# Will this change to a Trainium2 kernel pass its check?

The kernel runs 3 model parts in a row (switch, bloom560, glmedge) on the 8 cores of one Trainium2 chip. It is written with Tile and Bass and kept as a source tree under src/, which a build step joins into one file. The check builds it, runs it in the instruction-level simulator with the race detector on, and compares the outputs with a reference. The source before the change passes.

## The change

~~~diff
--- a/src/bloom/attend.py
+++ b/src/bloom/attend.py
@@ -23,8 +23,8 @@
     def unit(i, head):
         part, first, width = slice(head * 64, head * 64 + 64), 896 - i * P, (i + 1) * P
         return Unit(b["q"][i // 4][part, i % 4 * P:(i % 4 + 1) * P], lambda n, w: b["k"][n][part, 0:w],
-                    lambda j: b["v"][j // 4][:, j % 4, part], b["bias"][:, head, first:first + width], width, head)
-    steps = [Step([unit(i, 0), unit(i, 1)], flip(n), finish(ORDER[n - 3:n + 1]) if n % 4 == 3 else None)
+                    lambda j: b["v"][j // 4][:, j % 4, part], b["bias"][:, head, first:first + width])
+    steps = [Step((unit(i, 0), unit(i, 1)), (i + 1) * P, flip(n), finish(ORDER[n - 3:n + 1]) if n % 4 == 3 else None)
              for n, i in enumerate(ORDER)]
     Pipeline(env, "bl", steps).run(extra)
 def swap(env, b):
--- a/src/bloom/qkv.py
+++ b/src/bloom/qkv.py
@@ -48,7 +48,7 @@
                 env.w.open("bl.qkv", mm)
             if not last:
                 p.values(part, n)
-    def copy(n):
-        evacuate(env, b["v"][n][:], p.vs[n][:], "dve")
+    def copy(n, on):
+        evacuate(env, b["v"][n][:], p.vs[n][:], on)
     return two_turns(lambda n: p.values(PARTS - 1, n), copy)
 
--- a/src/common/arena.py
+++ b/src/common/arena.py
@@ -4,7 +4,7 @@
 from src.common.kinds import BF16, F32, P
 SBUF_BYTES = 212_863 // 32 * 32
 SIZE = {"bf16": 2, "f32": 4, "i32": 4}
-BANKS = {"wide": (0, 2, 2), "mid": (4, 1, 2), "low": (6, 1, 2)}
+BANKS = {"wide": (0, 2, 2), "quad": (0, 1, 4), "mid": (4, 1, 2), "low": (6, 1, 2)}
 BANK_BYTES = 2048
 @dataclass
 class Slot:
--- a/src/common/attention.py
+++ b/src/common/attention.py
@@ -2,108 +2,121 @@
 from typing import Any, Callable
 from src.common.kinds import ACT, ALU, BF16, F32, P, bcast
 HEAD = 64
+PART = 512
 @dataclass
 class Unit:
     q: Any
     k: Callable
     v: Callable
     bias: Any
+@dataclass
+class Step:
+    units: tuple
     width: int
-    place: int = 0
-class Step:
-    def __init__(self, units, flip: Callable, finish: Callable = None):
-        self.units, self.flip, self.finish = units, flip, finish
-        self.out = self.total = None
+    flip: Callable
+    finish: Callable = None
+    def parts(self):
+        return [(n, min(PART, self.width - n * PART)) for n in range(-(-self.width // PART))]
 class Pipeline:
     def __init__(self, env, layer, steps):
         self.env, self.nc, self.layer, self.steps = env, env.nc, layer, steps
-        self.units = [(step, unit) for step in steps for unit in step.units]
-        self.s_ps, self.p, self.t_ps, self.pt = {}, {}, {}, {}
+        self.s_ps, self.p, self.total, self.t_ps, self.pt, self.out = {}, {}, {}, {}, {}, {}
     def sb(self, name):
         return self.env.sb(f"{self.layer}_at_{name}")
-    def scores(self, i):
-        unit = self.units[i][1]
-        ps = self.s_ps[i] = self.env.ps("wide", [P, 1024], F32)
-        self.nc.tensor.matmul(ps[:, 0:512], lhsT=self.env.consts.ident[:], rhs=self.env.consts.warm[:], start=True,
-                              stop=True)
-        for n in range(0, unit.width, 512):
-            w = min(512, unit.width - n)
-            mm = self.nc.tensor.matmul(ps[:, n:n + w], lhsT=unit.q, rhs=unit.k(n // 512, w), start=True, stop=True)
-            if i == n == 0:
-                self.env.w.open(f"{self.layer}.attn", mm)
-    def softmax(self, i):
-        step, unit = self.units[i]
-        w, s, top = unit.width, self.sb("s"), self.sb("top")
-        self.nc.vector.tensor_tensor_reduce(out=s[:, :w], in0=self.s_ps.pop(i)[:, :w], in1=unit.bias, scale=-1.0,
-                                            scalar=3.0e38, op0=ALU.add, op1=ALU.min, accum_out=top[:])
-        if step.total is None:
-            step.total = self.sb("sum")
-        p = self.p[i] = self.sb("p")
-        self.nc.scalar.activation(out=p[:, :w], in_=s[:, :w], func=ACT.Exp, bias=top[:], scale=-1.0,
-                                  accum_out=step.total[:, unit.place:unit.place + 1])
+    def idle(self, bank):
+        consts = self.env.consts
+        self.nc.tensor.matmul(bank[:], lhsT=consts.ident[:], rhs=consts.warm[:], start=True, stop=True)
+    def scores(self, i, n):
+        step = self.steps[i]
+        if n >= len(step.parts()):
+            return
+        w = step.parts()[n][1]
+        banks = [self.env.ps("quad", [P, PART], F32) for _ in step.units]
+        self.s_ps[i, n] = banks
+        for bank in banks if n == 0 else banks[:1]:
+            self.idle(bank)
+        for unit, bank in zip(step.units, banks):
+            mm = self.nc.tensor.matmul(bank[:, :w], lhsT=unit.q, rhs=unit.k(n, w), start=True, stop=True)
+        if i == n == 0:
+            self.env.w.open(f"{self.layer}.attn", mm)
+    def minimum(self, i):
+        step = self.steps[i]
+        s, tops = [self.sb("s") for _ in step.units], [3.0e38, 3.0e38]
+        for n, w in step.parts():
+            banks = self.s_ps.pop((i, n))
+            for u, unit in enumerate(step.units):
+                at, top = slice(n * PART, n * PART + w), self.sb("top")
+                self.nc.vector.tensor_tensor_reduce(
+                    out=s[u][:, at], in0=banks[u][:, :w], in1=unit.bias[:, at], scale=-1.0, scalar=tops[u],
+                    op0=ALU.add, op1=ALU.min, accum_out=top[:])
+                tops[u] = top[:]
+        return s, tops
+    def exp(self, i, s, tops):
+        w = self.steps[i].width
+        self.total[i] = self.sb("sum")
+        for u in range(2):
+            p = self.p[i, u] = self.sb("p")
+            self.nc.scalar.activation(out=p[:, :w], in_=s[u][:, :w], func=ACT.Exp, bias=tops[u], scale=-1.0,
+                                      accum_out=self.total[i][:, u:u + 1])
     def flip(self, i):
-        p = self.p.pop(i)
-        ps = self.t_ps[i] = self.env.ps("mid", [P, 8, P], BF16)
-        for j in range(self.units[i][1].width // P):
-            self.nc.tensor.transpose(ps[:, j, :], p[:, j * P:(j + 1) * P], self.env.consts.ident[:])
-    def cut(self, i):
-        tiles = self.units[i][1].width // P
-        return tiles if tiles < 4 else (tiles + 1) // 2
+        for u in range(2):
+            p = self.p.pop((i, u))
+            ps = self.t_ps[i, u] = self.env.ps("mid", [P, 8, P], BF16)
+            for j in range(self.steps[i].width // P):
+                self.nc.tensor.transpose(ps[:, j, :], p[:, j * P:(j + 1) * P], self.env.consts.ident[:])
     def copy(self, i, on):
-        tiles, cut = self.units[i][1].width // P, self.cut(i)
-        if on == "act":
-            self.pt[i] = self.sb("pt")
-            if cut < tiles:
-                self.nc.scalar.copy(out=self.pt[i][:, cut:tiles, :], in_=self.t_ps[i][:, cut:tiles, :])
-        else:
-            self.nc.vector.tensor_copy(out=self.pt[i][:, :cut, :], in_=self.t_ps.pop(i)[:, :cut, :])
+        tiles = self.steps[i].width // P
+        cut = tiles if tiles < 4 else (tiles + 1) // 2
+        for u in range(2):
+            if on == "act":
+                self.pt[i, u] = self.sb("pt")
+                if cut < tiles:
+                    self.nc.scalar.copy(out=self.pt[i, u][:, cut:tiles, :], in_=self.t_ps[i, u][:, cut:tiles, :])
+            else:
+                self.nc.vector.tensor_copy(out=self.pt[i, u][:, :cut, :], in_=self.t_ps.pop((i, u))[:, :cut, :])
     def values(self, i):
-        step, unit = self.units[i]
-        if step.out is None:
-            step.out = self.env.ps("low", [P, len(step.units), HEAD], F32)
-        pt, tiles = self.pt.pop(i), unit.width // P
-        for j in range(tiles):
-            self.nc.tensor.matmul(step.out[:, unit.place, :], lhsT=pt[:, j, :], rhs=unit.v(j), start=j == 0,
-                                  stop=j == tiles - 1)
-    def last_of_step(self, i):
-        return 0 <= i < len(self.units) and self.units[i][0].units[-1] is self.units[i][1]
+        step, tiles = self.steps[i], self.steps[i].width // P
+        out = self.out[i] = self.env.ps("low", [P, 2, HEAD], F32)
+        for u, unit in enumerate(step.units):
+            pt = self.pt.pop((i, u))
+            for j in range(tiles):
+                self.nc.tensor.matmul(out[:, u, :], lhsT=pt[:, j, :], rhs=unit.v(j), start=j == 0, stop=j == tiles - 1)
     def scale(self, i):
-        step, n = self.units[i][0], len(self.units[i][0].units)
-        inv = self.sb("inv")
-        self.nc.vector.reciprocal(out=inv[:, :n], in_=step.total[:, :n])
-        step.mix = self.sb("mix")
-        self.nc.vector.tensor_tensor(out=step.mix[:, :n * HEAD].rearrange("p (n c) -> p n c", n=n), in0=step.out[:],
-                                     in1=bcast(inv[:, :n], HEAD), op=ALU.mult)
-    def end(self, i):
-        step = self.units[i][0]
+        inv, mix = self.sb("inv"), self.sb("mix")
+        self.nc.vector.reciprocal(out=inv[:], in_=self.total.pop(i)[:])
+        self.nc.vector.tensor_tensor(out=mix[:].rearrange("p (n c) -> p n c", n=2), in0=self.out.pop(i)[:],
+                                     in1=bcast(inv[:], HEAD), op=ALU.mult)
+        return mix
+    def end(self, i, mix):
+        step = self.steps[i]
         if self.bank is None:
             self.bank = self.env.ps("low", [P, 4, P], F32)
-        step.flip(self.bank, step.mix)
+        step.flip(self.bank, mix)
         if step.finish:
             step.finish(self.bank)
             self.bank = None
     def run(self, extra):
-        n, self.bank = len(self.units), None
-        self.scores(0)
-        for i in range(n + 5):
+        n, self.bank = len(self.steps), None
+        for half in range(2):
+            self.scores(0, half)
+        for i in range(n + 2):
+            if 2 <= i:
+                self.values(i - 2)
+            if 1 <= i <= n:
+                self.flip(i - 1)
+                self.copy(i - 1, "act")
+            low = self.minimum(i) if i < n else None
             if i + 1 < n:
-                self.scores(i + 1)
-            if i < n:
-                self.softmax(i)
+                self.scores(i + 1, 0)
             if i < len(extra):
                 extra[i]()
-            if 3 <= i < n + 3:
-                self.values(i - 3)
+            if low:
+                self.exp(i, *low)
+            if i + 1 < n:
+                self.scores(i + 1, 1)
+            mix = self.scale(i - 2) if 2 <= i else None
             if 1 <= i <= n:
-                self.flip(i - 1)
-            if self.last_of_step(i - 3):
-                self.scale(i - 3)
-            if 1 <= i <= n:
-                self.copy(i - 1, "act")
-            if 2 <= i <= n:
-                self.copy(i - 2, "dve")
-            if i == n:
-                self.copy(n - 1, "dve")
-            if self.last_of_step(i - 4):
-                self.end(i - 4)
+                self.copy(i - 1, "dve")
+            if mix is not None:
+                self.end(i - 2, mix)
 
--- a/src/common/linear.py
+++ b/src/common/linear.py
@@ -14,7 +14,7 @@
         product(ps, n)
         each(ps, n)
 def two_turns(product, copy):
-    return [lambda: product(0), lambda: (copy(0), product(1)), lambda: copy(1)]
+    return [lambda: (product(0), product(1)), lambda: (copy(0, "dve"), copy(1, "act"))]
 def evacuate(env, out, in_, on, scale=None, bias=None):
     nc = env.nc
     if on == "act":
--- a/src/common/plan.py
+++ b/src/common/plan.py
@@ -19,12 +19,12 @@
 def attention_slots(layer):
     stage = f"{layer}.attn"
     return [
-        Slot(f"{layer}_at_s", (1024,), stage, stage, "f32", bufs=3),
-        Slot(f"{layer}_at_p", (1024,), stage, stage, bufs=3),
-        Slot(f"{layer}_at_pt", (8, 128), stage, stage, bufs=3),
-        Slot(f"{layer}_at_top", (1,), stage, stage, "f32", bufs=4),
+        Slot(f"{layer}_at_s", (1024,), stage, stage, "f32", bufs=4),
+        Slot(f"{layer}_at_p", (1024,), stage, stage, bufs=4),
+        Slot(f"{layer}_at_pt", (8, 128), stage, stage, bufs=4),
+        Slot(f"{layer}_at_top", (1,), stage, stage, "f32", bufs=8),
         Slot(f"{layer}_at_sum", (2,), stage, stage, "f32", bufs=4),
-        Slot(f"{layer}_at_inv", (2,), stage, stage, "f32", bufs=4),
+        Slot(f"{layer}_at_inv", (2,), stage, stage, "f32", bufs=2),
         Slot(f"{layer}_at_mix", (128,), stage, stage, bufs=2),
     ]
 
--- a/src/switch/attend.py
+++ b/src/switch/attend.py
@@ -8,25 +8,26 @@
 def attend(env, t, extra):
     nc = env.nc
     mix_t = t["mix_t"]
-    def flip(i):
+    def flip(tiles):
         def end(bank, mix):
-            width = 128 if i < 4 else 64
-            nc.tensor.matmul(bank[0:width, i % 4, :], lhsT=mix[:, 0:width], rhs=env.consts.mirror[:], start=i % 4 == 0,
-                             stop=i % 4 == 3, skip_group_check=True)
+            width = 128 if len(tiles) == 1 else 64
+            for n, i in enumerate(tiles):
+                nc.tensor.matmul(bank[0:width, i % 4, :], lhsT=mix[:, n * 64:n * 64 + width], rhs=env.consts.mirror[:],
+                                 start=i % 4 == 0, stop=i % 4 == 3, skip_group_check=True)
         return end
-    def finish(i):
+    def finish(last):
         def end(bank):
-            nc.vector.tensor_copy(out=mix_t[0:64, i - 3:i + 1, :], in_=bank[0:64, :, :])
-            if i == 3:
+            nc.vector.tensor_copy(out=mix_t[0:64, last - 3:last + 1, :], in_=bank[0:64, :, :])
+            if last == 3:
                 nc.vector.tensor_copy(out=mix_t[64:128, bass.ds(env.half * 4, 4), :], in_=bank[64:128, :, :])
-        return end
+        return end if last % 4 == 3 else None
     def unit(i, head):
         part, place = slice(head * 64, head * 64 + 64), slice(i * P, (i + 1) * P)
         q, bias, first = ((t["q"], t["bias_a"], 896), (t["qb"], t["bias_b"], 384))[head]
         return Unit(q[part, place], lambda n, w: t["k"][n][part, 0:w], lambda j: t["v"][:, j, part],
-                    bias[:, first - P * i:first - P * i + 1024], 1024, head)
-    steps = [Step([unit(i, head) for head in range(2 if i < 4 else 1)], flip(i), finish(i) if i % 4 == 3 else None)
-             for i in range(8)]
+                    bias[:, first - P * i:first - P * i + 1024])
+    steps = [Step((unit(i, 0), unit(i, 1)), 1024, flip([i]), finish(i)) for i in range(4)]
+    steps += [Step((unit(i, 0), unit(i + 1, 0)), 1024, flip([i, i + 1]), finish(i + 1)) for i in (4, 6)]
     Pipeline(env, "sw", steps).run(extra)
 def swap(env, t):
     t["mix_in"] = env.sb("sw_mix_in")
--- a/src/switch/qkv.py
+++ b/src/switch/qkv.py
@@ -58,7 +58,7 @@
         for j in range(4):
             at = slice((4 * n + j) * P, (4 * n + j + 1) * P)
             accumulate(env, banks[n][:, j, :], ((ht[:, k, at], t["wv"][:, k, :]) for k in range(KD)))
-    def copy(n):
-        evacuate(env, t["v"][:, 4 * n:4 * n + 4, :], banks[n][:], "dve")
+    def copy(n, on):
+        evacuate(env, t["v"][:, 4 * n:4 * n + 4, :], banks[n][:], on)
     return two_turns(product, copy)
 
~~~

## Review

Nothing has been printed yet beyond the diff, which rewrites the attention pipeline and adds a PSUM kind named quad. Which files does src/ hold, and what names are available for following the memory and the orders?

~~~text
$ wc -l src/*
    1 src/NAME
   32 src/bloom/attend.py
   11 src/bloom/config.py
   60 src/bloom/inputs.py
   69 src/bloom/mlp.py
   49 src/bloom/norm.py
   43 src/bloom/plan.py
   25 src/bloom/project.py
   53 src/bloom/qkv.py
  206 src/build.py
   64 src/common/arena.py
  108 src/common/attention.py
   40 src/common/consts.py
   36 src/common/env.py
   76 src/common/exchange.py
   15 src/common/kinds.py
   32 src/common/linear.py
   17 src/common/norms.py
    5 src/common/order.py
   58 src/common/pipe.py
   29 src/common/plan.py
   18 src/common/routes.py
   41 src/common/stream.py
    7 src/common/transpose.py
   29 src/common/vectors.py
    9 src/glm/config.py
   18 src/glm/down.py
   14 src/glm/fold.py
   34 src/glm/hidden.py
   10 src/glm/inputs.py
   16 src/glm/output.py
   21 src/glm/plan.py
   14 src/glm/prep.py
   15 src/main.py
  108 src/schedule.py
   33 src/switch/attend.py
   16 src/switch/combine.py
   14 src/switch/config.py
   73 src/switch/experts.py
   43 src/switch/inputs.py
   55 src/switch/plan.py
   21 src/switch/project.py
   63 src/switch/qkv.py
   53 src/switch/route.py
 1754 total
~~~

The listing shows 44 files, among them src/common/arena.py, where the change adds the quad kind from bank 0 on. How does the arena place SBUF slots and PSUM banks, and what happens when two kinds cover the same banks?

~~~text
$ cat -n src/common/arena.py | sed -n '1,64p'
1	from dataclasses import dataclass
2	from math import prod
3	from concourse import mybir
4	from src.common.kinds import BF16, F32, P
5	SBUF_BYTES = 212_863 // 32 * 32
6	SIZE = {"bf16": 2, "f32": 4, "i32": 4}
7	BANKS = {"wide": (0, 2, 2), "mid": (4, 1, 2), "low": (6, 1, 2)}
8	BANK_BYTES = 2048
9	@dataclass
10	class Slot:
11	    name: str
12	    shape: tuple
13	    first: str
14	    last: str
15	    dtype: str = "bf16"
16	    bufs: int = 1
17	    parts: int = P
18	    @property
19	    def bytes(self):
20	        return -(-prod(self.shape) * SIZE[self.dtype] // 32) * 32
21	def place(slots, order):
22	    at = {stage: i for i, stage in enumerate(order)}
23	    spans = {s.name: (at[s.first], at[s.last]) for s in slots}
24	    assert len(spans) == len(slots), "two slots have one name"
25	    placed, offsets = [], {}
26	    for s in sorted(slots, key=lambda s: (spans[s.name][0] - spans[s.name][1], -s.bytes * s.bufs)):
27	        a, b = spans[s.name]
28	        taken = sorted((o, o + n) for o, n, c, d in placed if c <= b and a <= d)
29	        off = 0
30	        for lo, hi in taken:
31	            if off + s.bytes * s.bufs <= lo:
32	                break
33	            off = max(off, hi)
34	        assert off + s.bytes * s.bufs <= SBUF_BYTES, f"{s.name}: {off} + {s.bytes * s.bufs} bytes do not fit"
35	        placed.append((off, s.bytes * s.bufs, a, b))
36	        offsets[s.name] = off
37	    return offsets
38	class Arena:
39	    def __init__(self, env, slots, order):
40	        self.slots = {s.name: s for s in slots}
41	        self.offsets = place(slots, order)
42	        self.types = {"bf16": BF16, "f32": F32, "i32": mybir.dt.int32}
43	        self.pool = env.stack.enter_context(env.tc.tile_pool(name="arena", bufs=1))
44	        self.banks = env.stack.enter_context(env.tc.psum_pool(name="banks", bufs=1))
45	        self.order, self.now, self.count = list(order), 0, 0
46	    def enter(self, stage):
47	        self.now += 1
48	        assert self.order[self.now - 1] == stage, f"stage {stage} is out of order"
49	    def sbuf(self, name):
50	        s = self.slots[name]
51	        now = self.order[self.now - 1]
52	        live = self.order[self.order.index(s.first):self.order.index(s.last) + 1]
53	        assert now in live, f"{name} lives in {live}, not in {now}"
54	        self.count += 1
55	        return self.pool.tile(
56	            [s.parts, *s.shape], self.types[s.dtype], name=f"{name}_{self.count}", tag=name, bufs=s.bufs,
57	            offset=self.offsets[name])
58	    def psum(self, name, shape, dtype):
59	        first, banks, bufs = BANKS[name]
60	        self.count += 1
61	        assert prod(shape[1:]) * (4 if dtype == F32 else 2) <= banks * BANK_BYTES
62	        return self.banks.tile(
63	            shape, dtype, name=f"{name}_{self.count}", tag=name, bufs=bufs, offset=first * BANK_BYTES,
64	            padded_shape=[P, banks * BANK_BYTES // (4 if dtype == F32 else 2)] if len(shape) == 2 else None)
~~~

Arena line 62 gives tiles a fixed offset per kind, with the kind as tag, so quad and wide share bytes from bank 0 under two tags. The listing gave src/common/attention.py 108 lines. What does the old pipeline file look like, so that order of issue per engine can be compared with the change?

~~~text
$ cat -n src/common/attention.py | sed -n '1,80p'
1	from dataclasses import dataclass
2	from typing import Any, Callable
3	from src.common.kinds import ACT, ALU, BF16, F32, P, bcast
4	HEAD = 64
5	@dataclass
6	class Unit:
7	    q: Any
8	    k: Callable
9	    v: Callable
10	    bias: Any
11	    width: int
12	    place: int = 0
13	class Step:
14	    def __init__(self, units, flip: Callable, finish: Callable = None):
15	        self.units, self.flip, self.finish = units, flip, finish
16	        self.out = self.total = None
17	class Pipeline:
18	    def __init__(self, env, layer, steps):
19	        self.env, self.nc, self.layer, self.steps = env, env.nc, layer, steps
20	        self.units = [(step, unit) for step in steps for unit in step.units]
21	        self.s_ps, self.p, self.t_ps, self.pt = {}, {}, {}, {}
22	    def sb(self, name):
23	        return self.env.sb(f"{self.layer}_at_{name}")
24	    def scores(self, i):
25	        unit = self.units[i][1]
26	        ps = self.s_ps[i] = self.env.ps("wide", [P, 1024], F32)
27	        self.nc.tensor.matmul(ps[:, 0:512], lhsT=self.env.consts.ident[:], rhs=self.env.consts.warm[:], start=True,
28	                              stop=True)
29	        for n in range(0, unit.width, 512):
30	            w = min(512, unit.width - n)
31	            mm = self.nc.tensor.matmul(ps[:, n:n + w], lhsT=unit.q, rhs=unit.k(n // 512, w), start=True, stop=True)
32	            if i == n == 0:
33	                self.env.w.open(f"{self.layer}.attn", mm)
34	    def softmax(self, i):
35	        step, unit = self.units[i]
36	        w, s, top = unit.width, self.sb("s"), self.sb("top")
37	        self.nc.vector.tensor_tensor_reduce(out=s[:, :w], in0=self.s_ps.pop(i)[:, :w], in1=unit.bias, scale=-1.0,
38	                                            scalar=3.0e38, op0=ALU.add, op1=ALU.min, accum_out=top[:])
39	        if step.total is None:
40	            step.total = self.sb("sum")
41	        p = self.p[i] = self.sb("p")
42	        self.nc.scalar.activation(out=p[:, :w], in_=s[:, :w], func=ACT.Exp, bias=top[:], scale=-1.0,
43	                                  accum_out=step.total[:, unit.place:unit.place + 1])
44	    def flip(self, i):
45	        p = self.p.pop(i)
46	        ps = self.t_ps[i] = self.env.ps("mid", [P, 8, P], BF16)
47	        for j in range(self.units[i][1].width // P):
48	            self.nc.tensor.transpose(ps[:, j, :], p[:, j * P:(j + 1) * P], self.env.consts.ident[:])
49	    def cut(self, i):
50	        tiles = self.units[i][1].width // P
51	        return tiles if tiles < 4 else (tiles + 1) // 2
52	    def copy(self, i, on):
53	        tiles, cut = self.units[i][1].width // P, self.cut(i)
54	        if on == "act":
55	            self.pt[i] = self.sb("pt")
56	            if cut < tiles:
57	                self.nc.scalar.copy(out=self.pt[i][:, cut:tiles, :], in_=self.t_ps[i][:, cut:tiles, :])
58	        else:
59	            self.nc.vector.tensor_copy(out=self.pt[i][:, :cut, :], in_=self.t_ps.pop(i)[:, :cut, :])
60	    def values(self, i):
61	        step, unit = self.units[i]
62	        if step.out is None:
63	            step.out = self.env.ps("low", [P, len(step.units), HEAD], F32)
64	        pt, tiles = self.pt.pop(i), unit.width // P
65	        for j in range(tiles):
66	            self.nc.tensor.matmul(step.out[:, unit.place, :], lhsT=pt[:, j, :], rhs=unit.v(j), start=j == 0,
67	                                  stop=j == tiles - 1)
68	    def last_of_step(self, i):
69	        return 0 <= i < len(self.units) and self.units[i][0].units[-1] is self.units[i][1]
70	    def scale(self, i):
71	        step, n = self.units[i][0], len(self.units[i][0].units)
72	        inv = self.sb("inv")
73	        self.nc.vector.reciprocal(out=inv[:, :n], in_=step.total[:, :n])
74	        step.mix = self.sb("mix")
75	        self.nc.vector.tensor_tensor(out=step.mix[:, :n * HEAD].rearrange("p (n c) -> p n c", n=n), in0=step.out[:],
76	                                     in1=bcast(inv[:, :n], HEAD), op=ALU.mult)
77	    def end(self, i):
78	        step = self.units[i][0]
79	        if self.bank is None:
80	            self.bank = self.env.ps("low", [P, 4, P], F32)
~~~

Attention line 80 opens the low bank inside end, and the read stopped there. In which order did the old run method issue scores, softmax, values, flip, scale, copy, end and the extra calls?

~~~text
$ cat -n src/common/attention.py | sed -n '77,108p'
77	    def end(self, i):
78	        step = self.units[i][0]
79	        if self.bank is None:
80	            self.bank = self.env.ps("low", [P, 4, P], F32)
81	        step.flip(self.bank, step.mix)
82	        if step.finish:
83	            step.finish(self.bank)
84	            self.bank = None
85	    def run(self, extra):
86	        n, self.bank = len(self.units), None
87	        self.scores(0)
88	        for i in range(n + 5):
89	            if i + 1 < n:
90	                self.scores(i + 1)
91	            if i < n:
92	                self.softmax(i)
93	            if i < len(extra):
94	                extra[i]()
95	            if 3 <= i < n + 3:
96	                self.values(i - 3)
97	            if 1 <= i <= n:
98	                self.flip(i - 1)
99	            if self.last_of_step(i - 3):
100	                self.scale(i - 3)
101	            if 1 <= i <= n:
102	                self.copy(i - 1, "act")
103	            if 2 <= i <= n:
104	                self.copy(i - 2, "dve")
105	            if i == n:
106	                self.copy(n - 1, "dve")
107	            if self.last_of_step(i - 4):
108	                self.end(i - 4)
~~~

Old run line 93 calls extra before flip at line 98, while the changed run flips first at turn 1. Arena line 7 lists the kinds wide, mid and low, and quad joins wide at bank 0. Which places in src/ take PSUM tiles, and so may hold a wide or low tile while attention runs?

~~~text
$ grep -rnE '\.ps\(|two_turns|evacuate\(|banks\(' src
src/bloom/norm.py:33:        evacuate(env, b["ht"][:, half * 3:half * 3 + 3, :], flipped[half][:], on)
src/bloom/norm.py:48:            evacuate(env, out[:, k, :], flipped[:, i, :], "dve" if half else "act", scale=gain[:, k:k + 1],
src/bloom/inputs.py:32:    ps = env.ps("low", [P, 4], F32)
src/bloom/mlp.py:22:               [(on, lambda bank, i: evacuate(env, b["theirs"][:, part], bank[:], on))])
src/bloom/mlp.py:60:        copy = lambda: evacuate(env, at[n][:].rearrange("p k t -> p (k t)"), bank[:, 0:256], "dve" if n else "act")
src/bloom/attend.py:21:                evacuate(env, mix_t[:, run[0]:run[-1] + 1, :], bank[:, at:at + len(run), :], "dve", bias=b["b_v"][:])
src/bloom/qkv.py:4:from src.common.linear import evacuate, two_turns
src/bloom/qkv.py:16:        self.ps = {name: env.ps("wide", [P, 1024], F32) for name in "qk"}
src/bloom/qkv.py:17:        self.vs = [env.ps("mid", [P, 4, P], F32) for _ in range(2)]
src/bloom/qkv.py:34:        evacuate(env, b["q"][n][:], self.ps["q"][:, part], "dve", scale=0.125, bias=b["b_q"][:])
src/bloom/qkv.py:35:        evacuate(env, b["k"][n][:], self.ps["k"][:, part], "act", bias=b["b_k"][:])
src/bloom/qkv.py:52:        evacuate(env, b["v"][n][:], p.vs[n][:], "dve")
src/bloom/qkv.py:53:    return two_turns(lambda n: p.values(PARTS - 1, n), copy)
src/switch/experts.py:11:        ps = env.ps("low" if k == 2 else "mid", [P, 2, COLS], F32)
src/switch/experts.py:14:        evacuate(env, out[:, k:k + 2, :, :], ps[:].rearrange("p k (e s) -> p k e s", e=EXPERTS), "act" if k == 2 else "dve")
src/switch/experts.py:42:        return Job(product, [(on, lambda bank, i: evacuate(env, t["back"][j][:, part], bank[:, 0:384], on))],
src/switch/route.py:10:    ps = env.ps("low", [P, EXPERTS], F32)
src/switch/route.py:15:    row = env.ps("low", [P, P], F32)
src/switch/route.py:25:    ps = env.ps("low", [P, EXPERTS], F32)
src/switch/route.py:41:    flipped = env.ps("low", [P, STACK, P], BF16)
src/switch/qkv.py:3:from src.common.linear import accumulate, evacuate, two_turns
src/switch/qkv.py:27:            evacuate(env, t["ht"][:, :, at], flipped.pop((g, i))[:], "act" if i == 0 else "dve")
src/switch/qkv.py:45:    ps = {name: env.ps("wide", [P, 1024], F32) for name in "qk"}
src/switch/qkv.py:50:        evacuate(env, t["k"][n][:], ps["k"][:, part], "act")
src/switch/qkv.py:52:    evacuate(env, backwards(t["q"][0:64, :]), tiles[0:64], "dve", scale=0.125)
src/switch/qkv.py:53:    evacuate(env, backwards(t["qb"][64:128, :]), tiles[64:128, bass.ds(env.half * 4, 4), :], "dve", scale=0.125)
src/switch/qkv.py:57:        banks[n] = env.ps("mid", [P, 4, P], F32)
src/switch/qkv.py:62:        evacuate(env, t["v"][:, 4 * n:4 * n + 4, :], banks[n][:], "dve")
src/switch/qkv.py:63:    return two_turns(product, copy)
src/common/transpose.py:3:    out = env.ps(bank, [P, n, P], BF16)
src/common/pipe.py:14:        self.banks = [env.ps(slot, [P, 512], F32) for slot in slots]
src/common/vectors.py:20:        ps = env.ps("low", [P, P], BF16)
src/common/linear.py:8:    ps = env.ps(bank, [P, 512], F32)
src/common/linear.py:13:        ps = env.ps("low" if n else "mid", [P, width // 2], F32)
src/common/linear.py:16:def two_turns(product, copy):
src/common/linear.py:18:def evacuate(env, out, in_, on, scale=None, bias=None):
src/common/attention.py:26:        ps = self.s_ps[i] = self.env.ps("wide", [P, 1024], F32)
src/common/attention.py:46:        ps = self.t_ps[i] = self.env.ps("mid", [P, 8, P], BF16)
src/common/attention.py:63:            step.out = self.env.ps("low", [P, len(step.units), HEAD], F32)
src/common/attention.py:80:            self.bank = self.env.ps("low", [P, 4, P], F32)
(47 lines in all)
~~~

Both v banks and the flip tiles are mid, with two buffers. The src grep showed src/switch/qkv.py line 57 taking a mid bank inside product and line 63 returning two_turns. Where exactly do wide and mid tiles begin and end in this file, before attention starts?

~~~text
$ cat -n src/switch/qkv.py | sed -n '1,63p'
1	import concourse.bass as bass
2	from src.common.kinds import ALU, F32, P, bcast
3	from src.common.linear import accumulate, evacuate, two_turns
4	from src.common.norms import inverse_root, sum_squares
5	from src.common.transpose import transpose_blocks
6	from src.switch.config import D, EPS, KD
7	def norm(env, t):
8	    nc = env.nc
9	    t["ht"] = env.sb("sw_ht")
10	    scales, scaled, flipped = {}, {}, {}
11	    def squares(g):
12	        ss = scales[g] = env.sb("sw_ss")
13	        for i in (0, 1):
14	            sum_squares(env, ss[:, i:i + 1], t["x"][:, 2 * g + i, :], env.sb("sw_sq")[:], on="act" if i else "dve")
15	        inverse_root(env, ss[:], ss[:], 1.0 / D, EPS)
16	    def scale(g):
17	        for i in (0, 1):
18	            xs = scaled[g, i] = env.sb("sw_xs")
19	            nc.vector.tensor_scalar(out=xs[:], in0=t["x"][:, 2 * g + i, :], scalar1=scales[g][:, i:i + 1],
20	                                    scalar2=None, op0=ALU.mult)
21	    def flip(g):
22	        for i in (0, 1):
23	            flipped[g, i] = transpose_blocks(env, "low" if i else "mid", scaled.pop((g, i)), KD, step=KD)
24	    def copy(g):
25	        for i in (0, 1):
26	            at = slice((2 * g + i) * P, (2 * g + i + 1) * P)
27	            evacuate(env, t["ht"][:, :, at], flipped.pop((g, i))[:], "act" if i == 0 else "dve")
28	    for g in range(6):
29	        for back, stage in ((0, squares), (1, scale), (1, flip), (2, copy)):
30	            if 0 <= g - back < 4:
31	                stage(g - back)
32	def gained_weights(env, t):
33	    nc = env.nc
34	    for name in "qkv":
35	        raw = t["raw_" + name]
36	        w = t["w" + name] = env.sb("sw_w" + name)
37	        ga = bcast(t["g_a"][:], 64)
38	        nc.gpsimd.tensor_tensor(out=w[:, :, 0:64], in0=raw[:, :, bass.ds(env.half * 64, 64)], in1=ga, op=ALU.mult)
39	        nc.gpsimd.tensor_tensor(out=w[:, :, 64:128], in0=raw[:, :, 128:192], in1=ga, op=ALU.mult)
40	def backwards(ap):
41	    return ap.rearrange("p (n t) -> p n t", t=P)[:, :, ::-1]
42	def project(env, t):
43	    ht = t["ht"]
44	    t["q"], t["qb"], t["k"] = env.sb("sw_q"), env.sb("sw_qb"), [env.sb(f"sw_k{n}") for n in range(2)]
45	    ps = {name: env.ps("wide", [P, 1024], F32) for name in "qk"}
46	    for n in range(2):
47	        part = slice(n * 512, (n + 1) * 512)
48	        for name in "qk":
49	            accumulate(env, ps[name][:, part], ((t["w" + name][:, k, :], ht[:, k, part]) for k in range(KD)))
50	        evacuate(env, t["k"][n][:], ps["k"][:, part], "act")
51	    tiles = ps["q"][:].rearrange("p (n t) -> p n t", t=P)
52	    evacuate(env, backwards(t["q"][0:64, :]), tiles[0:64], "dve", scale=0.125)
53	    evacuate(env, backwards(t["qb"][64:128, :]), tiles[64:128, bass.ds(env.half * 4, 4), :], "dve", scale=0.125)
54	def values(env, t):
55	    ht, banks = t["ht"], {}
56	    def product(n):
57	        banks[n] = env.ps("mid", [P, 4, P], F32)
58	        for j in range(4):
59	            at = slice((4 * n + j) * P, (4 * n + j + 1) * P)
60	            accumulate(env, banks[n][:, j, :], ((ht[:, k, at], t["wv"][:, k, :]) for k in range(KD)))
61	    def copy(n):
62	        evacuate(env, t["v"][:, 4 * n:4 * n + 4, :], banks[n][:], "dve")
63	    return two_turns(product, copy)
~~~

The src grep showed src/bloom/qkv.py lines 16 and 17 taking two wide and two mid tiles when the projection starts. Which methods write and read the v banks, and what does the returned list of turns hold?

~~~text
$ cat -n src/bloom/qkv.py | sed -n '1,53p'
1	from src.bloom.config import KQ
2	from src.common.exchange import broadcasts
3	from src.common.kinds import F32, P
4	from src.common.linear import evacuate, two_turns
5	PARTS = 3
6	KP = KQ // PARTS
7	def share(env, b):
8	    hall = b["hall"] = [env.sb(f"bl_hall{part}") for part in range(PARTS)]
9	    broadcasts(env, [
10	        (hall[part][:].rearrange("p r k t -> p r (k t)"),
11	         b["ht"][:, part * KP:(part + 1) * KP, :].rearrange("p k t -> p (k t)"), "repeat", "R p x -> S p R x")
12	        for part in range(PARTS)])
13	class Projections:
14	    def __init__(self, env, b):
15	        self.env, self.nc, self.b = env, env.nc, b
16	        self.ps = {name: env.ps("wide", [P, 1024], F32) for name in "qk"}
17	        self.vs = [env.ps("mid", [P, 4, P], F32) for _ in range(2)]
18	    def rows(self, name, part, n):
19	        for k in range(KP):
20	            mm = self.nc.tensor.matmul(
21	                self.ps[name][:, n * 512:(n + 1) * 512].rearrange("p (r t) -> p r t", r=4),
22	                lhsT=self.b["w" + name][:, part * KP + k, :], rhs=self.b["hall"][part][:, n * 4:(n + 1) * 4, k, :],
23	                start=part == k == 0, stop=part == PARTS - 1 and k == KP - 1)
24	        return mm
25	    def values(self, part, n):
26	        for i in range(4):
27	            for k in range(KP):
28	                self.nc.tensor.matmul(
29	                    self.vs[n][:, i, :], lhsT=self.b["hall"][part][:, 4 * n + i, k, :],
30	                    rhs=self.b["wv"][:, part * KP + k, :], start=part == k == i == 0,
31	                    stop=part == PARTS - 1 and k == KP - 1 and i == 3, skip_group_check=True)
32	    def copy(self, n):
33	        env, b, part = self.env, self.b, slice(n * 512, (n + 1) * 512)
34	        evacuate(env, b["q"][n][:], self.ps["q"][:, part], "dve", scale=0.125, bias=b["b_q"][:])
35	        evacuate(env, b["k"][n][:], self.ps["k"][:, part], "act", bias=b["b_k"][:])
36	def project(env, b):
37	    for name in "qkv":
38	        b[name] = [env.sb(f"bl_{name}{n}") for n in range(2)]
39	    p = Projections(env, b)
40	    for part in range(PARTS):
41	        last = part == PARTS - 1
42	        for n in range(2):
43	            for name in "qk":
44	                mm = p.rows(name, part, n)
45	            if last:
46	                p.copy(n)
47	            if last and n == 0:
48	                env.w.open("bl.qkv", mm)
49	            if not last:
50	                p.values(part, n)
51	    def copy(n):
52	        evacuate(env, b["v"][n][:], p.vs[n][:], "dve")
53	    return two_turns(lambda n: p.values(PARTS - 1, n), copy)
~~~

Both qkv files read v banks only in copy. The listing named src/schedule.py with 108 lines, and the diff shows attend passing on a list called extra. In which order are switch's projection, attention and extras called, and what is in the extra list?

~~~text
$ cat -n src/schedule.py | sed -n '1,80p'
1	from src.bloom import attend as bl_attend
2	from src.bloom import inputs as bl_inputs
3	from src.bloom import mlp as bl_mlp
4	from src.bloom import norm as bl_norm
5	from src.bloom import project as bl_project
6	from src.bloom import qkv as bl_qkv
7	from src.bloom.plan import BL_SLOTS
8	from src.common.env import Env
9	from src.common.linear import keep_warm
10	from src.common.plan import COMMON_SLOTS, attention_slots
11	from src.common.vectors import LATE
12	from src.glm import down as gl_down
13	from src.glm import hidden as gl_hidden
14	from src.glm import inputs as gl_inputs
15	from src.glm import output as gl_output
16	from src.glm import prep as gl_prep
17	from src.glm.plan import GL_SLOTS
18	from src.switch import attend as sw_attend
19	from src.switch import combine as sw_combine
20	from src.switch import experts as sw_experts
21	from src.switch import inputs as sw_inputs
22	from src.switch import project as sw_project
23	from src.switch import qkv as sw_qkv
24	from src.switch import route as sw_route
25	from src.switch.plan import SW_SLOTS
26	ORDER = ["sw.norm", "sw.qkv", "sw.attn", "sw.proj", "sw.combine", "bl.norm", "bl.qkv", "bl.attn", "bl.proj", "bl.up",
27	         "bl.down", "gl.prep", "gl.hidden", "gl.down", "gl.out"]
28	def run(tc, ins, outs):
29	    slots = COMMON_SLOTS + SW_SLOTS + BL_SLOTS + GL_SLOTS + attention_slots("sw") + attention_slots("bl")
30	    env = Env(tc, ins, outs, slots, ORDER, sw_inputs.SW_LOADS + bl_inputs.BL_LOADS + gl_inputs.GL_LOADS)
31	    with tc.manual_schedule():
32	        switch(env)
33	        bloom(env)
34	        glm(env)
35	    env.close()
36	def switch(env):
37	    t, b, g = env.t, env.b, env.g
38	    env.enter("sw.norm")
39	    sw_inputs.load_tokens(env, t)
40	    sw_inputs.load_attention(env, t)
41	    env.find_core()
42	    env.consts.first()
43	    sw_inputs.load_tables(env, t)
44	    sw_inputs.load_own(env, t)
45	    late = env.vec.load(LATE, "v_late_rows")
46	    env.w.open("start")
47	    sw_qkv.norm(env, t)
48	    sw_qkv.gained_weights(env, t)
49	    env.consts.rest()
50	    sw_attend.prepare(env, t)
51	    bl_inputs.clear_folded(env, b)
52	    bl_inputs.load_folded(env, b)
53	    env.enter("sw.qkv")
54	    sw_qkv.project(env, t)
55	    gl_inputs.load_small(env, g)
56	    bl_inputs.alibi(env, b)
57	    env.enter("sw.attn")
58	    t["v"] = env.sb("sw_v")
59	    sw_attend.attend(env, t, sw_qkv.values(env, t))
60	    sw_attend.swap(env, t)
61	    env.enter("sw.proj")
62	    env.vec.turn(LATE, late, "v_late")
63	    sw_route.busiest(env, t)
64	    sw_route.setup(env, t)
65	    keep_warm(env, 8)
66	    sw_project.project_out(env, t)
67	    first = sw_experts.one_round(env, t, meanwhile=lambda: while_tokens_travel(env))
68	    env.enter("sw.combine")
69	    env.w.open("ln1", env.arrived(first[0][-1]))
70	    bl_inputs.load_rows(env, b)
71	    sw_combine.more_rounds(env, t)
72	    sw_combine.output(env, t, first, bl_norm.watch_first(env, t))
73	def while_tokens_travel(env):
74	    sw_route.turn_pickers(env, env.t)
75	    keep_warm(env, 10)
76	    bl_inputs.fold(env, env.b)
77	def bloom(env):
78	    t, b = env.t, env.b
79	    env.enter("bl.norm")
80	    bl_norm.first_norm(env, t, b)
~~~

Schedule lines 31 and 59 hand the list from two_turns to attend under a manual schedule. Where do the documents speak of manual scheduling, offset tiles and a tile that shares bytes with another?

~~~text
$ grep -rnE 'manual_schedule|offset=|same bytes|bad read|shares? (its|the) bytes|share bytes' docs
(library or docs, not printed)
~~~

The document grep pointed to 02-tile.md lines 48 to 65 on offset tiles and lines 184 to 194 on the manual schedule. What does Tile do when an older tile is read after a newer tile on the same bytes was written?

~~~text
$ cat -n docs/trainium-docs/programming-models/02-tile.md | sed -n '24,70p'
(library or docs, not printed)
~~~

For tiles placed with offset=, 02-tile.md line 48 makes the first write wait for the last use of tiles written before on the same bytes. The document grep pointed to 02-tile.md line 184 for the manual schedule, where each engine keeps written order if engines= is not given, as here. What does that section say of waits which the written order makes circular?

~~~text
$ cat -n docs/trainium-docs/programming-models/02-tile.md | sed -n '160,215p'
(library or docs, not printed)
~~~

By 02-tile.md line 206, the compile stops if a pool slot that an instruction needs is freed only by one written later on its own engine. The src grep listed evacuate at src/common/linear.py line 18 and two_turns at line 16. Which engine does evacuate use for each value of on, and does two_turns return exactly the list that attend runs?

~~~text
$ cat -n src/common/linear.py | sed -n '1,32p'
1	from src.common.kinds import ACT, ALU, F32, P
2	def accumulate(env, out, pairs):
3	    pairs = list(pairs)
4	    mms = [env.nc.tensor.matmul(out, lhsT=lhsT, rhs=rhs, start=i == 0, stop=i == len(pairs) - 1)
5	           for i, (lhsT, rhs) in enumerate(pairs)]
6	    return mms[0], mms[-1]
7	def keep_warm(env, turns, bank="mid"):
8	    ps = env.ps(bank, [P, 512], F32)
9	    for _ in range(turns):
10	        env.nc.tensor.matmul(ps[:], lhsT=env.consts.ident[:], rhs=env.consts.warm[:], start=True, stop=True)
11	def halves(env, width, product, each):
12	    for n in range(2):
13	        ps = env.ps("low" if n else "mid", [P, width // 2], F32)
14	        product(ps, n)
15	        each(ps, n)
16	def two_turns(product, copy):
17	    return [lambda: product(0), lambda: (copy(0), product(1)), lambda: copy(1)]
18	def evacuate(env, out, in_, on, scale=None, bias=None):
19	    nc = env.nc
20	    if on == "act":
21	        if scale is None and bias is None:
22	            return nc.scalar.copy(out=out, in_=in_)
23	        if bias is None:
24	            return nc.scalar.mul(out=out, in_=in_, mul=scale)
25	        return nc.scalar.activation(out=out, in_=in_, func=ACT.Identity, bias=bias, scale=1.0 if scale is None else scale)
26	    if scale is None and bias is None:
27	        return nc.vector.tensor_copy(out=out, in_=in_)
28	    if bias is None:
29	        return nc.vector.tensor_scalar(out=out, in0=in_, scalar1=scale, scalar2=None, op0=ALU.mult)
30	    if scale is None:
31	        return nc.vector.tensor_scalar(out=out, in0=in_, scalar1=bias, scalar2=None, op0=ALU.add)
32	    return nc.vector.tensor_scalar(out=out, in0=in_, scalar1=scale, scalar2=bias, op0=ALU.mult, op1=ALU.add)
~~~

Both attends pass extra unchanged, and evacuate picks ACT or DVE by on. Does the changed kernel pass, with the mid slots at turn 1 as the main risk?

## Verdict

1. The change runs a whole step per turn, splits scores into four quad banks and moves both v copies to turn 1, behind flip(0).
2. Quad and wide share banks 0 to 3. For offset tiles, 02-tile.md line 48 makes the first write wait for the last use of tiles written before on the same bytes. In the switch layer, scores(i+1, n) needs banks that minimum(i) frees, and minimum precedes the DVE copies.
3. Main risk, mid: arena line 7 gives two slots, both held by the v banks when flip(0) starts. Old line 93 ran extra before flip. On ACT in the switch layer, both pt copies now precede the copy of v bank 1, so a fixed slot order would deadlock. DVE can copy v bank 0 after minimum(1), flip(0) unit 0 takes that slot, ACT and DVE copy it out, and unit 1 can reuse it. This needs slots given as they free. Old low tiles (lines 63 and 80) support that: strict rotation would put bloom's fourth out on the open bank. The policy itself was not read, so this stays open.
4. Low: scale frees out before the next values.
5. Chained minima keep the maximum; a tile as scalar is likely accepted, open. Likely passes.

Forecast: passes.

## The check

~~~text
tile_stack_switch_bloom560_glmedge.py: 42 modules, 1605 lines
Relative error of output 0 in the simulator: 3.939e-03
Relative error of output 1 in the simulator: 6.661e-03
Relative error of output 2 in the simulator: 7.801e-03
1 passed
~~~

## What the pass rests on

The check passed, so the first flip found slots in the two mid buffers although both v banks held them. The choice to test is the engine of v bank 0's copy in two_turns. With that copy on ACT, behind the pt copies that wait for the first flip, does the build still find an order?

Arena line 7 gives mid two slots, and both v banks hold them when flip(0) is written in turn 1. In the switch layer, on ACT, the pt copies of flip(0) stand ahead of the copy of v bank 1. There the copy of v bank 0 on DVE is therefore what frees the first slot. Moved to ACT, it stands behind pt copies that wait for transposes, which wait for a slot that only the later ACT copies free. In the switch layer, Tile's scheduler should stop the build with a deadlock on slots.

~~~diff
--- a/src/common/linear.py
+++ b/src/common/linear.py
@@ -14,7 +14,7 @@
         product(ps, n)
         each(ps, n)
 def two_turns(product, copy):
-    return [lambda: (product(0), product(1)), lambda: (copy(0, "dve"), copy(1, "act"))]
+    return [lambda: (product(0), product(1)), lambda: (copy(0, "act"), copy(1, "act"))]
 def evacuate(env, out, in_, on, scale=None, bias=None):
     nc = env.nc
     if on == "act":
~~~

Likely refused at the build: Tile's scheduler should report a deadlock, with the transposes of the switch layer's first flip waiting for a mid slot held by a v bank, and no core should run.

~~~text
tile_stack_switch_bloom560_glmedge.py: 42 modules, 1605 lines
E   concourse.bass_interp.DeadlockException: Deadlock detected!
E   Tile mid_98_506 (needed by I-507, InstMatmult from src/common/attention.py:66) is waiting for a slot of tag 'mid' of pool 'banks' (bufs=2); all of that tag's slots are held by mid_91_446, mid_92_471.
E   If the tiles on a line above must be live at the same time, raise bufs= for their tag or give some of them another tag.
E   If tiles on the same bytes must be live at the same time, give one of them other bytes, for example with offset= or a larger ring window.
Core 0 deadlocked waiting for tile slot mid_98_506 (space=PSUM, bytes=262144, tag=Some("mid_banks_98")) in I-507
(cores stuck: [0]; every core's waits and its program are in check.log)
1 failed
~~~

## Why

In src/common/attention.py the changed run writes flip(0) before extra[1], so in the switch layer the v banks hold both mid buffers when flip(0) comes. The changed two_turns in src/common/linear.py copies v bank 0 on DVE, where no pt copy of flip(0) precedes it, and the check passed. With that one copy moved to ACT, behind flip(0)'s pt copies, the build stopped: mid_98_506, needed by the transpose at attention.py line 66, waited for a mid slot while mid_91_446 and mid_92_471, likely the v banks, held both. The runs do not isolate how flip(0)'s second unit got its slot. In the switch layer, the source before the change and the version that passed had v bank 0's copy on DVE, ahead of DVE's pt copies; the version that failed had it on ACT, behind flip(0)'s pt copies.

Read before the verdict: src/common/arena.py:1-64, src/common/attention.py:1-80, src/common/attention.py:77-108, src/switch/qkv.py:1-63, src/bloom/qkv.py:1-53, src/schedule.py:1-80, docs/trainium-docs/programming-models/02-tile.md:24-70, docs/trainium-docs/programming-models/02-tile.md:160-215, src/common/linear.py:1-32.
